# Will this change to a Trainium2 kernel pass its check?

The kernel runs 3 model parts in a row (gemma, jetmoe, whisper) on the 8 cores of one Trainium2 chip. It is written with Tile and Bass and kept as a source tree under src/, which a build step joins into one file. The check builds it, runs it in the instruction-level simulator with the race detector on, and compares the outputs with a reference. The source before the change passes.

## The change

~~~diff
--- a/src/common/ring.py
+++ b/src/common/ring.py
@@ -10,21 +10,21 @@
         return self.ring.holding(self.first, self.first + len(self.sources))
     def load(self, sync):
         ring = self.ring
-        for i, (src, shape) in enumerate(self.sources, self.first):
-            if i >= ring.count:
-                sync.wait_ge(ring.freed, i - ring.count + 1)
-            size = 1
-            for extent in shape:
-                size *= extent
-            dst = ring.slots[i % ring.count][:, 0:size]
-            if len(shape) == 2:
-                dst = dst.rearrange("p (a d) -> p a d", a=shape[0])
-            step = dst.shape[1] // self.parts
-            for at in range(0, dst.shape[1], step):
+        for part in range(self.parts):
+            for i, (src, shape) in enumerate(self.sources, self.first):
+                if i >= ring.count and part == 0:
+                    sync.wait_ge(ring.freed, i - ring.count + 1)
+                size = 1
+                for extent in shape:
+                    size *= extent
+                dst = ring.slots[i % ring.count][:, 0:size]
+                if len(shape) == 2:
+                    dst = dst.rearrange("p (a d) -> p a d", a=shape[0])
                 if self.window and len(ring.dues) >= self.window:
                     sync.wait_ge(*ring.dues[-self.window])
-                sem = ring.due(i)
-                sync.dma_start(out=dst[:, at : at + step], in_=src[:, at : at + step]).then_inc(sem, 16)
+                step = dst.shape[1] // self.parts
+                some = slice(part * step, (part + 1) * step)
+                sync.dma_start(out=dst[:, some], in_=src[:, some]).then_inc(ring.due(i), 16)
 class Ring:
     def __init__(self, sems, count):
         self.count, self.slots = count, []
--- a/src/schedule.py
+++ b/src/schedule.py
@@ -1,6 +1,6 @@
 from src.common.handover import in_place, to_everyone
 from src.common.order import Warm, look_back
-from src.gemma.config import NT
+from src.gemma.config import NG, NT
 from src.gemma.order_attention import attention_half
 from src.gemma.down import output_columns, store as store_gemma
 from src.gemma.plan import place_output
@@ -19,30 +19,30 @@
     background, before_x, cross_half, first_norm, first_residual, mlp_half as whisper_mlp, queries, self_attention,
 )
 from src.whisper.plan import open_exchange, place_first, place_late, place_middle, place_small, place_x
-def early_pieces(j, end, window=1):
+def early_pieces(j, end, parts=1):
     first = len(j.ring.slots)
     add_slots(j, end)
-    load_ring(j, first, end, window=window, parts=4)
+    load_ring(j, first, end, window=2, parts=parts)
 def gemma(g, j):
     attention_half(g)
     place_gates(j)
     load_gates(j)
     first_units(g)
     other_units(g, 1)
-    j.pieces = weight_pieces(j.ins)
-    place_ring(j)
-    early_pieces(j, 2)
     other_units(g, 2)
 def gemma_to_jetmoe(g, j):
     place_output(g)
     j.x = in_place(g.out_all, D_JETMOE)
+    j.pieces = weight_pieces(j.ins)
+    place_ring(j)
+    look_back(g.nc, [g.hid[NT - 1, NG - 1]])
     early_pieces(j, 3)
     down_tile(g, 0)
     first_part(j)
-    early_pieces(j, 5, window=8)
+    early_pieces(j, 5)
     down_tile(g, 1)
     second_part(j)
-    early_pieces(j, EARLY)
+    early_pieces(j, EARLY, parts=4)
     down_tile(g, 2)
     third_part(j)
     down_tile(g, 3, lambda: fourth_part(j))
~~~

## Review

The diff reorders the loop of load in src/common/ring.py, so that parts come outermost and pieces innermost, and moves the early pieces in src/schedule.py. The first question is how ring.due, ring.dues, ring.freed and holding are defined around that hunk, and which semaphore each piece's parts increment.

~~~text
$ cat -n src/common/ring.py | sed -n '1,80p'
1	from dataclasses import dataclass
2	@dataclass
3	class Feed:
4	    ring: "Ring"
5	    first: int
6	    sources: list
7	    window: int = None
8	    parts: int = 1
9	    def listed(self):
10	        return self.ring.holding(self.first, self.first + len(self.sources))
11	    def load(self, sync):
12	        ring = self.ring
13	        for i, (src, shape) in enumerate(self.sources, self.first):
14	            if i >= ring.count:
15	                sync.wait_ge(ring.freed, i - ring.count + 1)
16	            size = 1
17	            for extent in shape:
18	                size *= extent
19	            dst = ring.slots[i % ring.count][:, 0:size]
20	            if len(shape) == 2:
21	                dst = dst.rearrange("p (a d) -> p a d", a=shape[0])
22	            step = dst.shape[1] // self.parts
23	            for at in range(0, dst.shape[1], step):
24	                if self.window and len(ring.dues) >= self.window:
25	                    sync.wait_ge(*ring.dues[-self.window])
26	                sem = ring.due(i)
27	                sync.dma_start(out=dst[:, at : at + step], in_=src[:, at : at + step]).then_inc(sem, 16)
28	class Ring:
29	    def __init__(self, sems, count):
30	        self.count, self.slots = count, []
31	        self.fed = sems.many("fed", count)
32	        self.freed = sems.one("freed")
33	        self.counts = [0] * count
34	        self.dues = []
35	        self.complete = {}
36	    def holding(self, first, end):
37	        return [self.slots[i % self.count] for i in range(first, min(end, first + self.count))]
38	    def feed(self, first, sources, window=None, parts=1):
39	        return Feed(self, first, sources, window, parts)
40	    def due(self, i):
41	        n = i % self.count
42	        self.counts[n] += 16
43	        self.complete[i] = self.fed[n], self.counts[n]
44	        self.dues.append(self.complete[i])
45	        return self.fed[n]
46	    def take(self, engine, i):
47	        engine.wait_ge(*self.complete[i])
48	        return self.slots[i % self.count]
49	class Signals:
50	    def __init__(self):
51	        self.owed = []
52	    def __call__(self, instruction, *sems):
53	        queue = [*self.owed, *sems]
54	        if queue:
55	            instruction.then_inc(queue[0], 1)
56	        self.owed = queue[1:]
57	class Blocks:
58	    def __init__(self, ring, engine, first, count, per_piece):
59	        self.ring, self.engine, self.first, self.per_piece = ring, engine, first, per_piece
60	        self.left, self.pieces = [per_piece] * count, []
61	    def at(self, n, width):
62	        i, at = divmod(n, self.per_piece)
63	        while len(self.pieces) <= i:
64	            self.pieces.append(self.ring.take(self.engine, self.first + len(self.pieces)))
65	        return self.pieces[i][:, at * width : (at + 1) * width]
66	    def used(self, n):
67	        i = n // self.per_piece
68	        self.left[i] -= 1
69	        return [] if self.left[i] else [self.ring.freed]
~~~

Lines 40-45 of src/common/ring.py give each piece one fed semaphore per slot, raised by 16 per part, and complete keeps the last due. Candidate hazards: a feed longer than the ring, a window wait met by other increments, a slot tile placed over live memory. Which callers pass parts or window, and where is load_ring defined?

~~~text
$ grep -rnE 'load_ring|parts=|window=|\.feed\(|early_pieces|place_ring|add_slots|EARLY|weight_pieces|Ring\(|PIECES|\.listed\(|\.load\(' src
src/jetmoe/down.py:6:    COMPLETE, CUT_BANKS, DOWN, DOWN_BANKS, GROUPS, LAST, NF, N_BANKS, N_GROUPS, N_PIECES, PER_BANK, SEND_BEHIND, SUMS, TB,
src/jetmoe/down.py:31:        piece = k.ring.take(k.nc.tensor, 2 * N_PIECES + n)
src/jetmoe/down.py:72:    slots = k.ring.holding(2 * N_PIECES, 2 * N_PIECES + len(DOWN))
src/jetmoe/config.py:27:N_PIECES = ND * F // PIECE
src/jetmoe/config.py:30:EARLY = 7
src/jetmoe/config.py:46:SEND_BEHIND = 2 * N_PIECES + COMPLETE[1]
src/jetmoe/plan.py:31:def place_ring(k):
src/jetmoe/plan.py:32:    k.ring = Ring(k.sems, RING)
src/jetmoe/plan.py:33:def add_slots(k, end):
src/jetmoe/routed.py:5:    BLOCKS_BEFORE, BLOCKS_PER_PIECE, ND, NF, N_BANKS, N_GROUPS, N_PIECES, PER_BANK, SUMS, TB,
src/jetmoe/routed.py:28:        self.blocks = Blocks(k.ring, k.nc.tensor, phase * N_PIECES, N_PIECES, BLOCKS_PER_PIECE)
src/jetmoe/routed.py:69:    slots = k.ring.holding(0, N_PIECES)
src/jetmoe/routed.py:81:    slots = k.ring.holding(N_PIECES, 2 * N_PIECES)
src/jetmoe/loads.py:4:from src.jetmoe.config import DOWN, N_PIECES, OWN, PIECE, QOWN, TB
src/jetmoe/loads.py:11:    k.stream.section("jetmoe_shared", loads, window=(0, 2))
src/jetmoe/loads.py:17:def load_ring(k, first, end, **how):
src/jetmoe/loads.py:18:    k.stream.section(f"ring{first}", [k.ring.feed(first, k.pieces[first:end], **how)])
src/jetmoe/loads.py:23:def weight_pieces(ins):
src/jetmoe/loads.py:27:        pieces += [(v[:, ts(c, PIECE)], (PIECE,)) for c in range(N_PIECES)]
src/whisper/loads.py:25:    k.stream.section("whisper_second", [*keys, full, middle, mem(k, 3), up_bias], after=after, window=(3, 3))
src/schedule.py:9:from src.jetmoe.config import D as D_JETMOE, EARLY, LAST, OWN, RING, TB, batch_columns
src/schedule.py:10:from src.jetmoe.loads import load_gates, load_ring, weight_pieces
src/schedule.py:15:from src.jetmoe.plan import add_slots, place_gates, place_last_bank, place_ring
src/schedule.py:22:def early_pieces(j, end, window=1):
src/schedule.py:24:    add_slots(j, end)
src/schedule.py:25:    load_ring(j, first, end, window=window, parts=4)
src/schedule.py:32:    j.pieces = weight_pieces(j.ins)
src/schedule.py:33:    place_ring(j)
src/schedule.py:34:    early_pieces(j, 2)
src/schedule.py:39:    early_pieces(j, 3)
src/schedule.py:42:    early_pieces(j, 5, window=8)
src/schedule.py:45:    early_pieces(j, EARLY)
src/schedule.py:70:    add_slots(j, RING)
src/schedule.py:71:    load_ring(j, EARLY, RING)
src/schedule.py:78:    load_ring(j, RING, None)
src/gemma/loads.py:32:    k.stream.section("gemma_first", loads, window=(8, 8))
src/common/stream.py:35:    def section(self, name, loads, after=None, window=None):
src/common/stream.py:41:                done.setdefault((self.began, 1), []).extend(load.listed())
src/common/stream.py:51:                    item.load(sync)
src/common/ring.py:38:    def feed(self, first, sources, window=None, parts=1):
~~~

The grep shows parts and window passed to load_ring from early_pieces alone, and load_ring in src/jetmoe/loads.py line 17; lines 71 and 78 of src/schedule.py pass neither. The placement hazard follows from add_slots in src/jetmoe/plan.py line 33. Which addresses do the slots take, and with what count and window?

~~~text
$ cat -n src/jetmoe/plan.py | sed -n '1,75p'
1	from src.common.arena import Space
2	from src.common.ring import Ring
3	from src.common.types import F32, I32, N_CORES, P
4	from src.jetmoe.config import (
5	    BATCHES, CAP, D, DSL, E, FSJ, FSL, IN_SBUF, ND, NF, N_BANKS, OWN, PIECE, RING, T, TB, batch_width,
6	)
7	def place_gates(k):
8	    k.gates = k.map.tile("gates", "gates", [P, TB, E])
9	    k.gT16 = k.map.tile("gates", "gT16", [P, ND])
10	def place_early(k):
11	    m: Space = k.map
12	    k.ws = m.tile("shared", "ws", [P, 2, ND, FSL])
13	    k.wsd = m.tile("shared", "wsd", [P, FSJ, DSL])
14	    k.gates_own = m.tile("early", "gates_own", [OWN, E])
15	    k.lower = m.tile("early", "lower", [P, P])
16	    k.iota1 = m.tile("early", "iota1", [P, CAP], F32)
17	    k.before = m.tile("early", "before", [P, E + 1])
18	    k.pair = m.tile("early", "pair", [P, OWN])
19	    k.is_mine = m.tile("early", "is_mine", [P, E], F32)
20	    k.total = m.tile("early", "total", [P, E])
21	    k.gT = m.tile("early", "gT", [P, ND], F32)
22	    k.pos1 = m.tile("early", "pos1", [P, TB, E], F32)
23	    k.pick = m.tile("early", "pick", [P, TB, CAP])
24	    k.starts = m.tile("early", "starts", [1, E + 1], I32)
25	    k.weigh = m.tile("early", "weigh", [P, 2, OWN])
26	    k.groups = m.tile("early", "groups", [P, N_CORES + 1])
27	    k.limit = m.tile("early", "limit", [N_CORES + 1, 1], F32)
28	    k.flag = m.tile("early", "flag", [1, 1], I32)
29	    k.ssq = m.tile("early", "ssq", [P, TB], F32)
30	    k.rstd = m.tile("early", "rstd", [P, TB], F32)
31	def place_ring(k):
32	    k.ring = Ring(k.sems, RING)
33	def add_slots(k, end):
34	    for n in range(len(k.ring.slots), end):
35	        k.ring.slots.append(k.map.tile(f"slot{n}", f"slot{n}", [P, PIECE]))
36	def place_start(k):
37	    m = k.map
38	    k.xT = m.tile("xT", "xT", [P, ND, T])
39	    k.sx = m.tile("rows", "sx", [P, D])
40	    k.hT = m.tile("rows", "hT", [P, ND, CAP])
41	    k.hsT = m.tile("rows", "hsT", [P, 2, T])
42	    k.s_send = m.tile("rows", "s_send", [P, TB, DSL])
43	    k.slot_rstd = m.tile("rows", "slot_rstd", [P, CAP], F32)
44	    k.hs_last = m.tile("rows", "hs_last", [P, FSL])
45	    k.sg_last = m.tile("rows", "sg_last", [P, FSL], F32)
46	    k.bank = [None, *(m.bank("all", [P, 512], turn=i) for i in range(1, N_BANKS))]
47	def place_last_bank(k):
48	    k.bank[0] = k.map.bank("all", [P, 512])
49	def place_experts(k):
50	    m = k.map
51	    k.hs_all = m.tile("hs_all", "hs_all", [P, FSJ, T])
52	    k.y_recv = [m.tile("arrive", f"y_recv{i}", [P, 2, batch_width(i)]) for i in range(len(BATCHES))]
53	    k.near, k.far = [], []
54	    for i, in_sbuf in enumerate(IN_SBUF):
55	        n, rows = batch_width(i), T - in_sbuf * OWN
56	        k.near.append(m.tile("near", f"near{i}", [P, in_sbuf // 2, n]))
57	        k.far.append([k.nc.dram_tensor(f"far{i}", [rows, n], k.near[i].dtype)] if rows else [])
58	    k.sg = m.tile("sg", "sg", [P, NF, CAP], F32)
59	def place_routed(k):
60	    k.map.free("xT")
61	    k.hid = k.map.tile("routed", "hid", [P, NF, CAP])
62	    k.yw = k.map.tile("routed", "yw", [P, ND, 2, N_CORES, 16])
63	def place_send(k):
64	    k.map.free("shared")
65	    k.y_send = [k.map.tile("send", f"y_send{i}", [P, 2, batch_width(i)]) for i in range(len(BATCHES))]
66	def open_exchange(k, *hand_over):
67	    landing = [k.hs_all, k.sx[0:OWN, :], *k.y_recv, *k.near, *(far for fars in k.far for far in fars), *hand_over]
68	    k.ex = k.net.open(landing, sends=3 + 2 * len(BATCHES) + len(hand_over) * 2, lanes=7)
~~~

The call in src/schedule.py line 25 hands the pieces through load_ring to k.stream.section, as the grep printed for src/jetmoe/loads.py line 18. What does a section wait for before its loads run, how does it use listed(), and on which engine do the loads stand?

~~~text
$ cat -n src/common/stream.py | sed -n '1,80p'
1	from dataclasses import dataclass
2	from src.common.order import start_after
3	from src.common.steps import critical
4	from src.common.types import P
5	N_SEMS = 24
6	@dataclass
7	class Load:
8	    tiles: list
9	    pieces: list
10	def by_partition(ap):
11	    rest = " ".join("abc"[: len(ap.shape) - 1])
12	    return ap.rearrange(f"(p k) {rest} -> p k {rest}", p=P)
13	def by_tile(ap):
14	    rest = " ".join("abc"[: len(ap.shape) - 1])
15	    return ap.rearrange(f"(t p) {rest} -> p t {rest}", p=P)
16	def as_row(ap):
17	    return ap.rearrange("(o n) -> o n", o=1)
18	def in_steps(tile, src, step):
19	    return Load([tile], [(tile[:, i : i + step], src[:, i : i + step]) for i in range(0, tile.shape[1], step)])
20	def whole(tile, src):
21	    return Load([tile], [(tile[:], src)])
22	class Stream:
23	    def __init__(self, tc, sems):
24	        self.tc, self.nc, self.sems = tc, tc.nc, sems
25	        self.turns = sems.many("load", N_SEMS)
26	        self.began = sems.one("stream_began")
27	        self.turn = 0
28	    def _listed(self, load, counts, done):
29	        for dst, src in load.pieces:
30	            sem = self.turns[self.turn % N_SEMS]
31	            self.turn += 1
32	            counts[sem] = counts.get(sem, 0) + 16
33	            done.setdefault((sem, counts[sem]), []).extend(load.tiles)
34	            yield sem, counts[sem], dst, src
35	    def section(self, name, loads, after=None, window=None):
36	        counts, done, queue = {}, {}, []
37	        for load in loads:
38	            if isinstance(load, Load):
39	                queue.extend(self._listed(load, counts, done))
40	            else:
41	                done.setdefault((self.began, 1), []).extend(load.listed())
42	                queue.append(load)
43	        sync, landed = self.nc.sync, []
44	        with critical(self, name, done) as section:
45	            if after is not None:
46	                start_after(self.tc, section, after)
47	            if (self.began, 1) in done:
48	                sync.nop().then_inc(self.began, 1)
49	            for item in queue:
50	                if not isinstance(item, tuple):
51	                    item.load(sync)
52	                    continue
53	                sem, value, dst, src = item
54	                if window and len(landed) >= max(window):
55	                    sync.wait_ge(*landed[-window[1]])
56	                if len(landed) >= N_SEMS:
57	                    sync.wait_ge(*landed[-N_SEMS])
58	                sync.dma_start(out=dst, in_=src).then_inc(sem, 16)
59	                landed.append((sem, value))
60	    def behind(self, pieces, earlier):
61	        for n, (dst, src) in enumerate(pieces):
62	            load = self.nc.sync.dma_start(out=dst, in_=src)
63	            if n == 0:
64	                start_after(self.tc, load.ins, earlier)
65	    def aside(self, engine, pieces):
66	        for dst, src in pieces:
67	            engine.dma_start(out=dst, in_=src)
~~~

The hunks move early_pieces behind other_units and place_output and add look_back on g.hid. What is the full order of placements and sections in src/schedule.py, and what stands between the early pieces before and after the change?

~~~text
$ cat -n src/schedule.py | sed -n '1,80p'
1	from src.common.handover import in_place, to_everyone
2	from src.common.order import Warm, look_back
3	from src.gemma.config import NT
4	from src.gemma.order_attention import attention_half
5	from src.gemma.down import output_columns, store as store_gemma
6	from src.gemma.plan import place_output
7	from src.gemma.order_mlp import down_tile, end as end_gemma, first_units, last_share, other_units
8	from src.jetmoe.combine import store, sum_batch
9	from src.jetmoe.config import D as D_JETMOE, EARLY, LAST, OWN, RING, TB, batch_columns
10	from src.jetmoe.loads import load_gates, load_ring, weight_pieces
11	from src.jetmoe.order import (
12	    begin_start, end, fall_back, first_part, fourth_part, gather, last_rows, last_sums, last_tiles, load_counts,
13	    projections, rows, second_part, shared_tile, third_part, turn_half,
14	)
15	from src.jetmoe.plan import add_slots, place_gates, place_last_bank, place_ring
16	from src.whisper.config import D as D_WHISPER
17	from src.whisper.loads import load_first
18	from src.whisper.order import (
19	    background, before_x, cross_half, first_norm, first_residual, mlp_half as whisper_mlp, queries, self_attention,
20	)
21	from src.whisper.plan import open_exchange, place_first, place_late, place_middle, place_small, place_x
22	def early_pieces(j, end, window=1):
23	    first = len(j.ring.slots)
24	    add_slots(j, end)
25	    load_ring(j, first, end, window=window, parts=4)
26	def gemma(g, j):
27	    attention_half(g)
28	    place_gates(j)
29	    load_gates(j)
30	    first_units(g)
31	    other_units(g, 1)
32	    j.pieces = weight_pieces(j.ins)
33	    place_ring(j)
34	    early_pieces(j, 2)
35	    other_units(g, 2)
36	def gemma_to_jetmoe(g, j):
37	    place_output(g)
38	    j.x = in_place(g.out_all, D_JETMOE)
39	    early_pieces(j, 3)
40	    down_tile(g, 0)
41	    first_part(j)
42	    early_pieces(j, 5, window=8)
43	    down_tile(g, 1)
44	    second_part(j)
45	    early_pieces(j, EARLY)
46	    down_tile(g, 2)
47	    third_part(j)
48	    down_tile(g, 3, lambda: fourth_part(j))
49	    begin_start(j)
50	    turn_half(j, 0, 0)
51	    last_share(g)
52	    gather(j, 0)
53	    output_columns(g, 2)
54	    turn_half(j, 0, 1)
55	    gather(j, 1)
56	    turn_half(j, 1, 0)
57	    output_columns(g, 3)
58	    place_last_bank(j)
59	    turn_half(j, 1, 1)
60	    shared_tile(j, 0)
61	    gather(j, 2)
62	    turn_half(j, 2, 0)
63	    shared_tile(j, 1)
64	    turn_half(j, 2, 1)
65	    load_counts(j)
66	    end_gemma(g)
67	def jetmoe(g, j, w):
68	    store_gemma(g, range(NT - 1))
69	    look_back(g.nc, [g.out_all[NT - 1]])
70	    add_slots(j, RING)
71	    load_ring(j, EARLY, RING)
72	    store_gemma(g, [NT - 1])
73	    last_tiles(j)
74	    g.map.free("rows")
75	    j.map.free("hidden")
76	    fall_back(j)
77	    j.map.free("keep", "temp")
78	    load_ring(j, RING, None)
79	    place_x(w)
80	    projections(j, w.x_landing)
~~~

Line 35 of src/jetmoe/plan.py, in add_slots, puts each slot at a region named slot0 and on; a section in src/common/stream.py lines 35 to 48 lists them under began; lines 71 and 78 of src/schedule.py take one part. Where do the slot regions lie, and where are look_back, critical, g.hid and sync-queue users defined?

~~~text
$ grep -rnE 'slot|look_back|def critical|def start_after|\bhid\b.*(tile|=)|NG\b.*=|NT\b.*=|\"out_all\"' src
src/jetmoe/dispatch.py:37:def slot_scales_prepare(k):
src/jetmoe/dispatch.py:44:def slot_scales(k):
src/jetmoe/dispatch.py:47:    copy(k.nc, DVE, k.slot_rstd[:], out)
src/jetmoe/dispatch.py:51:            k.hT[:, j, :], gather_place(k, j), k.gT[:, j : j + 1], k.slot_rstd[:], ALU.mult, ALU.mult
src/jetmoe/dispatch.py:56:            ignore(k.tc, done, k.squares, "the slots' scales come from the squares already")
src/jetmoe/down.py:9:from src.jetmoe.routed import slots_matmul
src/jetmoe/down.py:14:    b, slot = down_place(blk)
src/jetmoe/down.py:15:    return slots_matmul(
src/jetmoe/down.py:16:        k, SUMS.one(k.bank[b:], slot), w, k.hid[:, fb, :],
src/jetmoe/down.py:17:        first=fb == 0, start=fb == 0 and slot == 0, stop=fb == NF - 1,
src/jetmoe/down.py:72:    slots = k.ring.holding(2 * N_PIECES, 2 * N_PIECES + len(DOWN))
src/jetmoe/down.py:78:        (p.full[3], 1): [k.hid, *slots],
src/jetmoe/config.py:29:RING = 11
src/jetmoe/overflow.py:80:    hid = [m.tile(region, region, [P, HALF, T], BF16) for region in ("dense_a", "dense_b")]
src/jetmoe/route.py:39:def number_slots(k):
src/jetmoe/route.py:70:def load_slots_in_use(k):
src/jetmoe/route.py:71:    (k.n_slots,) = load_values(k, k.starts[0:1, E : E + 1], [PE], 16, CAP, CLAMPED)
src/jetmoe/order.py:8:    evacuate_gathered, evacuate_tile, gather_tile, norm_scale, slot_scales, slot_scales_prepare, sum_squares,
src/jetmoe/order.py:16:    count_routed, load_slots_in_use, load_window_starts, make_tables, number_slots, owner_totals, pick_mine,
src/jetmoe/order.py:21:FETCHING = (PE, DVE, ACT, POOL, SP)
src/jetmoe/order.py:32:    number_slots(k)
src/jetmoe/order.py:62:    load_slots_in_use(k)
src/jetmoe/order.py:71:    slot_scales_prepare(k)
src/jetmoe/order.py:73:    slot_scales(k)
src/jetmoe/order.py:96:    k.map.free(*(f"slot{i}" for i in range(RING)), "sg", "hs_all")
src/jetmoe/plan.py:33:def add_slots(k, end):
src/jetmoe/plan.py:34:    for n in range(len(k.ring.slots), end):
src/jetmoe/plan.py:35:        k.ring.slots.append(k.map.tile(f"slot{n}", f"slot{n}", [P, PIECE]))
src/jetmoe/plan.py:43:    k.slot_rstd = m.tile("rows", "slot_rstd", [P, CAP], F32)
src/jetmoe/plan.py:61:    k.hid = k.map.tile("routed", "hid", [P, NF, CAP])
src/jetmoe/routed.py:18:def slots_matmul(k, out, lhsT, rhs, first, **how):
src/jetmoe/routed.py:35:            b, slot = divmod(f, PER_BANK)
src/jetmoe/routed.py:36:            mm = slots_matmul(
src/jetmoe/routed.py:38:                first=j == 0, start=j == 0 and slot == 0, stop=j == ND - 1,
src/jetmoe/routed.py:41:            if j == ND - 1 and (slot == PER_BANK - 1 or f == NF - 1):
src/jetmoe/routed.py:69:    slots = k.ring.holding(0, N_PIECES)
src/jetmoe/routed.py:70:    used = [k.hsT, k.hs_last, k.sg_last, k.rstd, k.const.ident, k.sg, k.hT, k.gT, k.slot_rstd, *k.bank]
src/jetmoe/routed.py:71:    with critical(k, "gate", {(p.tile3, 4): used + slots}):
src/jetmoe/routed.py:73:        nc.tensor.move_shape([k.shape_reg], [[(1, k.n_slots)]])
src/jetmoe/routed.py:81:    slots = k.ring.holding(N_PIECES, 2 * N_PIECES)
(104 lines in all)
~~~

The printed imports of src/schedule.py line 2 and src/common/stream.py line 2 take look_back and start_after from src/common/order.py. What does look_back make the build do with g.hid at NT-1, NG-1, and does it put an instruction or a wait on an engine?

~~~text
$ cat -n src/common/order.py | sed -n '1,70p'
1	from concourse import mybir
2	from src.common.types import P
3	def run(steps, count=None):
4	    while count is None or count > 0:
5	        try:
6	            next(steps)
7	        except StopIteration:
8	            return
9	        if count is not None:
10	            count -= 1
11	def start_after(tc, what, earlier, reason="keep bulk loads out of the exchange's way"):
12	    data = mybir.DependencyInfo(mybir.DependencyClass.Sync, mybir.DependencyReason.DATA)
13	    tc.add_manual_dep(what, earlier.ins.name, data, reason=reason)
14	def ignore(tc, later, earlier, reason):
15	    for one in earlier:
16	        tc.declare_no_dep(later.ins, one.ins, reason=reason)
17	def look_back(nc, tiles):
18	    nc.sync.keepalive_nop([nc.sync.lower_ap(tile[:]) for tile in tiles])
19	WIDTH = 512
20	def make_zeros(k, region):
21	    zeros = k.map.tile(region, "zeros", [P, WIDTH])
22	    k.nc.vector.memset(zeros[:], 0.0)
23	    return zeros
24	class Warm:
25	    def __init__(self, k, zeros, place=None):
26	        self.k, self.zeros = k, zeros
27	        self.place = place or (lambda bank: k.map.bank(bank, [P, WIDTH]))
28	    def __call__(self, count, bank):
29	        out, zeros = self.place(bank), self.zeros
30	        for _ in range(count):
31	            self.k.nc.tensor.matmul(out[:], zeros[:, 0:P], zeros[:], start=True, stop=True)
32	class Background:
33	    def __init__(self, k, units, needs):
34	        self.k, self.units, self.needs = k, units, needs
35	        self.evacuate, self.pending = None, ""
36	        self.loads = []
37	    def run(self, names, load=True):
38	        for name in names.split():
39	            assert not self.pending or not self.needs(name, self.pending), (name, self.pending)
40	            after = self.units.pop(name)()
41	            self.settle()
42	            self.evacuate, self.pending = after, name
43	            if self.loads and load:
44	                self.k.stream.behind([self.loads.pop(0)], self.k.last)
45	    def settle(self):
46	        if self.evacuate:
47	            self.evacuate()
48	        self.evacuate, self.pending = None, ""
~~~

Lines 17 and 18 of src/common/order.py make look_back a nop on the sync engine that reads the given tiles. The capped listing did not show the offsets of the slot regions or g.hid. What keys and regions does g.hid have in src/gemma, what values have NT and NG, and what is freed or placed there around the moved calls?

~~~text
$ grep -rnE '\bhid\b|^N[GT]\b|\bNG\b|out_all|map\.free|nc\.sync|release' src/gemma
src/gemma/order_mlp.py:9:    k.hid = {}
src/gemma/order_mlp.py:37:    k.ex_hid = k.net.open(k.hid.values(), sends=12, lanes=5)
src/gemma/order_mlp.py:58:            k.ex_hid.release(k.hid_mine[n % len(k.hid_mine)])
src/gemma/order_mlp.py:76:        k.map.free("work")
src/gemma/order_mlp.py:77:    k.map.free(f"hid{t}")
src/gemma/order_mlp.py:79:        k.map.free("wo", "w0", "w1_down")
src/gemma/order_mlp.py:84:    k.map.free("keep", "mine")
src/gemma/down.py:6:from src.gemma.config import COLS, D, NG, ROOT_D
src/gemma/down.py:8:ORDER = [(r, g, j) for some in (range(6), (6, 7)) for g in range(NG) for r in some for j in range(3)]
src/gemma/down.py:11:    pairs = [(k.hid[t, g][:, r, j, :], k.w_down[9 * r + 3 * g + j]) for r, g, j in ORDER]
src/gemma/down.py:21:    k.ex_out.everyone(k.out_all[t][:], own, **slots(1)).wait()
src/gemma/down.py:25:        rows, out = k.out_all[t][:].rearrange("p r c -> p (r c)"), k.out[P * t : P * t + P, :]
src/gemma/config.py:3:NT = 4
src/gemma/config.py:10:NG = 3
src/gemma/mlp.py:46:    k.ex_hid.everyone(k.hid[t, g][:], src[:], **slots(2)).wait()
src/gemma/plan.py:3:from src.gemma.config import COLS, D, FC, HD, KD, NG, NT, T
src/gemma/plan.py:67:        k.map.free(f"hid{t}")
src/gemma/plan.py:68:        k.hid.update({(t, g): k.map.tile(f"hid{t}", f"hid{t}{g}", [P, N_CORES, 3, P]) for g in range(NG)})
src/gemma/plan.py:74:    k.out_all = [m.tile("rows", f"out{t}", [P, N_CORES, COLS]) for t in range(NT)]
src/gemma/plan.py:75:    k.ex_out = k.net.open([k.rows["z"], *k.out_all], sends=8, lanes=8)
src/gemma/loads.py:41:    k.map.free(f"w{g}")
src/gemma/loads.py:46:    k.map.free(old or region)
~~~

The earlier listing for slot and look_back was cut before the memory map, while src/jetmoe/plan.py line 35 names the regions slot0 and on. Which file fixes the offsets of these regions, and which regions named hidden, keep, temp or gates stand beside them?

~~~text
$ grep -rnE 'slot[0-9{]|\"hidden\"|def free|def tile|\"gates\"|Region|region\(' src
src/main.py:9:def tile_stack_gemma_jetmoe_whisper_b_kernel(tc, ins, outs):
src/jetmoe/shared.py:20:    sg = k.map.tile("hidden", f"sg{b}", [P, FSL], F32) if p is None else k.sg_last
src/jetmoe/shared.py:21:    hs = k.map.tile("hidden", f"hs{b}", [P, FSL], BF16) if p is None else k.hs_last
src/jetmoe/order.py:96:    k.map.free(*(f"slot{i}" for i in range(RING)), "sg", "hs_all")
src/jetmoe/plan.py:8:    k.gates = k.map.tile("gates", "gates", [P, TB, E])
src/jetmoe/plan.py:9:    k.gT16 = k.map.tile("gates", "gT16", [P, ND])
src/jetmoe/plan.py:35:        k.ring.slots.append(k.map.tile(f"slot{n}", f"slot{n}", [P, PIECE]))
src/jetmoe/loads.py:6:    loads = [whole(k.gates, by_tile(k.ins["gates"])), whole(k.gT16, by_partition(k.ins["g_m"]))]
src/jetmoe/loads.py:15:        k.nc.scalar, [(k.gates_own[b::TB, :], k.ins["gates"][bass.ds(first + P * b, QOWN), :]) for b in range(TB)]
src/schedule.py:75:    j.map.free("hidden")
src/common/arena.py:25:    def tile(self, layer, region, name, shape, dtype):
src/common/arena.py:40:    def tile(self, region, name, shape, dtype=BF16):
src/common/arena.py:42:    def tiles(self, region, specs):
src/common/arena.py:44:    def free(self, *regions):
src/common/plan.py:27:        "gates": 256,
src/common/plan.py:30:_ALL = {"const": (_end(_GEMMA, "gates"), 1568)}
src/common/plan.py:36:    return {f"slot{i}": span for i, span in enumerate(spans)}
src/common/plan.py:41:    "gates": _GEMMA["gates"],
src/common/plan.py:43:    "hidden": (_GEMMA["h2"][0], 3200),
src/common/plan.py:68:    "w_mid": _on("slot5", 0, 18432),
src/common/plan.py:69:    "w_up": _on("slot7", 0, 18432),
src/common/plan.py:70:    "w_down": _on("slot3", 0, 18432),
src/common/plan.py:71:    "memT": _on("slot9", 0, 16384),
src/common/plan.py:73:    "land": _on("slot0", 0, 16384),
src/common/plan.py:74:    "small": _on("slot2", 0, 8192),
~~~

The grep of the gemma folder gives NT 4 and NG 3, and g.hid keyed (t, g) from src/gemma/plan.py line 68; the second grep points the slot spans to src/common/plan.py lines 27 to 74. On which bytes do slots 0 to 6 lie, and which gemma regions share them?

~~~text
$ cat -n src/common/plan.py | sed -n '1,80p'
1	SBUF_BYTES = 212_832
2	BANK_BYTES = 2048
3	N_BANKS = 8
4	def _stack(base, sizes):
5	    spans = {}
6	    for name, size in sizes.items():
7	        spans[name] = (base, size)
8	        base += size
9	    return spans
10	def _end(spans, name):
11	    return sum(spans[name])
12	_GEMMA = _stack(
13	    0,
14	    {
15	        "hid0": 18432,
16	        "hid1": 18432,
17	        "hid2": 18432,
18	        "hid3": 18432,
19	        "wo": 9216,
20	        "h2": 18432,
21	        "wr": 9216,
22	        "w0": 24576,
23	        "w1": 24576,
24	        "w2": 24576,
25	        "work": 22400,
26	        "keep": 4288,
27	        "gates": 256,
28	    },
29	)
30	_ALL = {"const": (_end(_GEMMA, "gates"), 1568)}
31	_GEMMA["w1_down"] = (_GEMMA["w1"][0], 8064)
32	_GEMMA["rows"] = (_GEMMA["w2"][0], 18432)
33	_GEMMA["mine"] = (_end(_GEMMA, "rows"), 4736)
34	def _slots(*places):
35	    spans = [(_GEMMA[name][0] + offset + 8192 * i, 8192) for name, offset, count in places for i in range(count)]
36	    return {f"slot{i}": span for i, span in enumerate(spans)}
37	_JETMOE = {
38	    **_slots(("w1", 8064, 2), ("wr", 0, 1), ("hid0", 0, 2), ("hid1", 0, 2), ("hid2", 0, 2), ("hid3", 0, 2)),
39	    "shared": (_GEMMA["work"][0], 16896),
40	    "early": (_GEMMA["work"][0] + 16896, 5504),
41	    "gates": _GEMMA["gates"],
42	    "route": (_GEMMA["h2"][0], 4512),
43	    "hidden": (_GEMMA["h2"][0], 3200),
44	    "zeros": (_GEMMA["wr"][0] + 8192, 1024),
45	    "hs_all": (_GEMMA["hid3"][0] + 16384, 11264),
46	    "arrive": (_GEMMA["h2"][0], 8192),
47	    "near": (_GEMMA["h2"][0] + 8192, 10240),
48	    "xT": (_GEMMA["w0"][0], 16384),
49	    "routed": (_GEMMA["w0"][0], 16384),
50	    "rows": (_GEMMA["w0"][0] + 16384, 16256),
51	    "sg": (_GEMMA["rows"][0], 14784),
52	    "temp": (_GEMMA["mine"][0], 3584),
53	    "keep": _GEMMA["keep"],
54	    "send": (_GEMMA["work"][0], 8192),
55	    "dense_a": (_GEMMA["hid3"][0] + 16384, 11264),
56	    "dense_b": (_GEMMA["rows"][0], 11264),
57	    "dense_w": (_GEMMA["h2"][0], 18432),
58	}
59	def _on(name, offset, size):
60	    return (_JETMOE[name][0] + offset, size)
61	_WHISPER = {
62	    "x": (_end(_JETMOE, "temp"), 2560),
63	    "load1": _on("sg", 0, 18432),
64	    "load2": _on("hs_all", 0, 11264),
65	    "load3": _on("shared", 8192, 8704),
66	    "keep": _on("keep", 0, 4288),
67	    "temp": _on("temp", 0, 3584),
68	    "w_mid": _on("slot5", 0, 18432),
69	    "w_up": _on("slot7", 0, 18432),
70	    "w_down": _on("slot3", 0, 18432),
71	    "memT": _on("slot9", 0, 16384),
72	    "kv": _on("routed", 0, 16384),
73	    "land": _on("slot0", 0, 16384),
74	    "small": _on("slot2", 0, 8192),
75	    "residual": _on("early", 0, 5504),
76	    "late1": _on("rows", 0, 12288),
77	    "residual2": _on("rows", 12288, 3968),
78	    "late2": _on("arrive", 0, 8192),
79	}
80	PLAN = {"all": _ALL, "gemma": _GEMMA, "jetmoe": _JETMOE, "whisper": _WHISPER}
~~~

The grep of the gemma folder shows k.map.free of work, hid, wo, w0 and w1_down in src/gemma/order_mlp.py lines 76 to 84, and release of hid_mine at line 58. When is hid (3, 2) sent, which regions are freed at each down_tile, and do they precede the moved early pieces?

~~~text
$ cat -n src/gemma/order_mlp.py | sed -n '1,80p'
1	from src.common.order import run
2	from src.gemma.config import NT
3	from src.gemma.down import down, output_columns
4	from src.gemma.loads import load_down, load_gate_up
5	from src.gemma.mlp import gate_up, gate_up_pipeline, send_hidden
6	from src.gemma.oproj import mlp_input, mlp_scale, residual, share
7	from src.gemma.plan import place_hidden
8	def first_units(k):
9	    k.hid = {}
10	    place_hidden(k, range(3))
11	    s0, s1, s2, s3 = (mlp_scale(k, t) for t in range(NT))
12	    u0, u1, u2, u3 = (gate_up(k, 0, t, t) for t in range(NT))
13	    share(k, 3, "y")
14	    share(k, 1, "x")
15	    run(u0, 1)
16	    residual(k, 2)
17	    run(u0, 1)
18	    share(k, 2, "x")
19	    mlp_input(k, 2)
20	    run(s0, 1)
21	    run(u0, 1)
22	    residual(k, 3)
23	    run(s0)
24	    run(u0)
25	    run(u1, 1)
26	    share(k, 3, "x")
27	    mlp_input(k, 3)
28	    run(u1, 1)
29	    run(s1, 1)
30	    run(u1, 1)
31	    run(s1)
32	    run(u1)
33	    run(u2, 3)
34	    run(s2, 1)
35	    place_hidden(k, (3,))
36	    k.ex.settle()
37	    k.ex_hid = k.net.open(k.hid.values(), sends=12, lanes=5)
38	    load_gate_up(k, 2, None)
39	    load_down(k, "wo", 8)
40	    send_hidden(k, 0, 0, 0)
41	    send_hidden(k, 0, 1, 1)
42	    run(u3, 1)
43	    run(s2)
44	    run(u2)
45	    send_hidden(k, 0, 2, 2)
46	    run(u3, 1)
47	    run(s3, 1)
48	    run(u3, 1)
49	    run(s3)
50	    run(u3)
51	    send_hidden(k, 0, 3, 3)
52	def other_units(k, g):
53	    if g == 1:
54	        load_down(k, "w0", 21)
55	    for t in range(NT):
56	        n = NT * g + t
57	        if n >= len(k.hid_mine):
58	            k.ex_hid.release(k.hid_mine[n % len(k.hid_mine)])
59	        gate_up_pipeline(k, g, t, n)
60	        send_hidden(k, g, t, n)
61	    if g == 1:
62	        load_down(k, "w1_down", 7, "w1")
63	def down_tile(k, t, between=None):
64	    steps = down(k, t)
65	    run(steps, 1)
66	    if t:
67	        share(k, t - 1, "z")
68	    if t > 1:
69	        output_columns(k, t - 2)
70	    if between:
71	        between()
72	    run(steps)
73	    if t == 0:
74	        k.ex_hid.settle()
75	        k.ex.settle()
76	        k.map.free("work")
77	    k.map.free(f"hid{t}")
78	    if t == NT - 1:
79	        k.map.free("wo", "w0", "w1_down")
80	def last_share(k):
~~~

Line 41 of src/common/stream.py marks the slots under began, and line 32 of src/jetmoe/plan.py makes the ring. The parts must divide the first axis of each piece: what are PIECE, the slot spans and the shapes that weight_pieces gives, and where else is ring.freed, ring.fed or ring.complete used?

~~~text
$ grep -rnE 'PIECE|freed|\.fed\b|\.complete|\.dues|\.due\(|ring\.take|began' src
src/jetmoe/down.py:6:    COMPLETE, CUT_BANKS, DOWN, DOWN_BANKS, GROUPS, LAST, NF, N_BANKS, N_GROUPS, N_PIECES, PER_BANK, SEND_BEHIND, SUMS, TB,
src/jetmoe/down.py:31:        piece = k.ring.take(k.nc.tensor, 2 * N_PIECES + n)
src/jetmoe/down.py:40:            p.signal(mm, *(sems + [p.freed] * ((a, c) == order[-1])))
src/jetmoe/down.py:72:    slots = k.ring.holding(2 * N_PIECES, 2 * N_PIECES + len(DOWN))
src/jetmoe/down.py:99:        k.nc.gpsimd.wait_ge(p.freed, SEND_BEHIND)
src/jetmoe/config.py:26:PIECE = 2 * UNIT
src/jetmoe/config.py:27:N_PIECES = ND * F // PIECE
src/jetmoe/config.py:28:BLOCKS_PER_PIECE = PIECE // P
src/jetmoe/config.py:46:SEND_BEHIND = 2 * N_PIECES + COMPLETE[1]
src/jetmoe/plan.py:5:    BATCHES, CAP, D, DSL, E, FSJ, FSL, IN_SBUF, ND, NF, N_BANKS, OWN, PIECE, RING, T, TB, batch_width,
src/jetmoe/plan.py:35:        k.ring.slots.append(k.map.tile(f"slot{n}", f"slot{n}", [P, PIECE]))
src/jetmoe/routed.py:5:    BLOCKS_BEFORE, BLOCKS_PER_PIECE, ND, NF, N_BANKS, N_GROUPS, N_PIECES, PER_BANK, SUMS, TB,
src/jetmoe/routed.py:15:        self.freed = k.ring.freed
src/jetmoe/routed.py:28:        self.blocks = Blocks(k.ring, k.nc.tensor, phase * N_PIECES, N_PIECES, BLOCKS_PER_PIECE)
src/jetmoe/routed.py:69:    slots = k.ring.holding(0, N_PIECES)
src/jetmoe/routed.py:80:    freed_by_act = {(0, PER_BANK * b): lambda b=b: wait(p.gated, b + 1) for b in range(N_BANKS)}
src/jetmoe/routed.py:81:    slots = k.ring.holding(N_PIECES, 2 * N_PIECES)
src/jetmoe/routed.py:84:        Projection(k, p, 1).run([(j, f) for j in range(ND) for f in range(NF)], freed_by_act)
src/jetmoe/loads.py:4:from src.jetmoe.config import DOWN, N_PIECES, OWN, PIECE, QOWN, TB
src/jetmoe/loads.py:27:        pieces += [(v[:, ts(c, PIECE)], (PIECE,)) for c in range(N_PIECES)]
src/common/stream.py:26:        self.began = sems.one("stream_began")
src/common/stream.py:41:                done.setdefault((self.began, 1), []).extend(load.listed())
src/common/stream.py:47:            if (self.began, 1) in done:
src/common/stream.py:48:                sync.nop().then_inc(self.began, 1)
src/common/ring.py:15:                sync.wait_ge(ring.freed, i - ring.count + 1)
src/common/ring.py:24:                if self.window and len(ring.dues) >= self.window:
src/common/ring.py:25:                    sync.wait_ge(*ring.dues[-self.window])
src/common/ring.py:26:                sem = ring.due(i)
src/common/ring.py:31:        self.fed = sems.many("fed", count)
src/common/ring.py:32:        self.freed = sems.one("freed")
src/common/ring.py:34:        self.dues = []
src/common/ring.py:35:        self.complete = {}
src/common/ring.py:43:        self.complete[i] = self.fed[n], self.counts[n]
src/common/ring.py:44:        self.dues.append(self.complete[i])
src/common/ring.py:45:        return self.fed[n]
src/common/ring.py:47:        engine.wait_ge(*self.complete[i])
src/common/ring.py:64:            self.pieces.append(self.ring.take(self.engine, self.first + len(self.pieces)))
src/common/ring.py:69:        return [] if self.left[i] else [self.ring.freed]
~~~

The looks showed slot spans inside w1, wr and the hid regions, of which down_tile frees the hid regions at src/gemma/order_mlp.py line 77, and one first-round piece per fed semaphore in each early load. The value of PIECE and the engines of the hid exchange were not shown. Does the check agree that each wait and placement holds?

## Verdict

1. The change issues parts outermost, sets the early window to 2, splits only pieces 5 and 6, and delays pieces 0 to 2 behind a sync nop on g.hid[3, 2].
2. In a feed longer than RING with several parts, SP would reach the wait on freed for a later piece before it issues the last part of the piece that holds the slot. load_ring(j, RING, None) takes parts=1 (ring.py:38), so its order is unchanged; split pieces 5 and 6 are below RING 11. Closed.
3. Window: dues before the split feed end at pieces 3 and 4. The order is 5, 6, 5, 6, 5, 6, 5, 6; from part 1 on, dues[-2] names the previous part of the same piece, and it is waited for before the next increment of that fed semaphore. Two parts never share one in flight. Closed.
4. complete (ring.py:43) ends at the last part, 64, so take waits for the whole piece. Closed.
5. Memory: slots 0 and 1 start at w1 + 8064, behind w1_down of 8064 bytes, and end at 24448 of 24576. Slot 2 is in wr; slots 3 to 6 are in hid0 and hid1, placed after down_tile 0 and 1 free them. Slots 0 and 1 only move later. Closed between slots and w1_down; the earlier free of wr was not read.
6. The nop follows send_hidden of tile 3, group 2, so no cycle is visible. The exchange code was not read, so this weighs most and stays open. A pass is likely.

Forecast: passes.

## The check

~~~text
tile_stack_gemma_jetmoe_whisper_b.py: 50 modules, 3237 lines
Relative error of output 0 in the simulator: 7.878e-03
Relative error of output 1 in the simulator: 8.921e-03
Relative error of output 2 in the simulator: 1.002e-02
1 passed
~~~

## What the pass rests on

The check passed, which does not show by itself which of steps 1 to 6 it rests on. The window of 2 with two interleaved pieces keeps increments of one fed semaphore apart. Does the library's race detector report a wait value that two DMA increments in flight could meet?

~~~text
$ grep -rnE 'SemaphoreRace|semaphore race|RaceCondition' lib/concourse
(library or docs, not printed)
~~~

The grep shows the detector has SemaphoreRace as a kind of RaceCondition, and points in lib/concourse/race_detector.pyi to lines 41 to 141; it did not show the rule for a wait. What do those lines say of waits, increments and descriptors not proven complete?

~~~text
$ cat -n lib/concourse/race_detector.pyi | sed -n '75,154p'
(library or docs, not printed)
~~~

Those lines say that each listed descriptor adds 1 of a DMA's immediate increment and the issuing sequencer the rest, but do not say when a wait is a race. Do the pages in docs/ say what happens when two DMAs in flight increment one semaphore and a wait names the lower value?

~~~text
$ grep -rnE 'SemaphoreRace|[Ss]emaphore race|in flight.*semaphore|semaphore.*in flight|same semaphore|different increments' docs
(library or docs, not printed)
~~~

Yes: docs/trainium-docs/engines/05-dma-engines.md line 152 says that with two transfers in flight on one semaphore, a wait for the lower count can pass early. The window of 2 equals the two pieces interleaved at src/schedule.py EARLY. Does the detector refuse a window of 3 there?

The window of 2 matches the two pieces, 5 and 6, whose parts alternate. From part 1 on, SP waits for the previous part of the same piece before it issues the next, so one fed semaphore never has two of these parts in flight. With 3, part 1 of piece 5 waits for piece 4 and joins part 0 in flight on fed[5]. Part 1 of piece 6 then waits for fed[5] at 16, a count that increments of both parts can reach. The race detector should stop the run there with a SemaphoreRace on a fed semaphore.

~~~diff
--- a/src/schedule.py
+++ b/src/schedule.py
@@ -22,7 +22,7 @@
 def early_pieces(j, end, parts=1):
     first = len(j.ring.slots)
     add_slots(j, end)
-    load_ring(j, first, end, window=2, parts=parts)
+    load_ring(j, first, end, window=3, parts=parts)
 def gemma(g, j):
     attention_half(g)
     place_gates(j)
~~~

The build succeeds and the run fails with a SemaphoreRace on the sync engine's wait in src/common/ring.py for the fed semaphore of piece 5 at 16, while two of its parts are in flight.

~~~text
tile_stack_gemma_jetmoe_whisper_b.py: 50 modules, 3237 lines
E   concourse.bass_interp.WorkerRaceCondition: Worker process crashed during simulation: 1 (exit code 1), 4 (exit code 1), 8 (exit code 1)
E   Worker 1 raised bass_rust.SemaphoreRace: SP (I-3878) waits for semaphore $176 fed5 >= 16, which can be met by SP (I-3872) (incremented it to 16) and also by SP (I-3876) (incremented it to 32): on hardware the wait may pass after either.
E   (The other workers' errors are in this exception's `raised`, and on stderr.)
1 failed
~~~

## Why

In src/schedule.py, early_pieces sets a window of 2, and src/common/ring.py loads pieces 5 and 6 in four alternating parts each. From part 1 on, ring.dues[-2] is the previous part of the same piece, so its wait comes before the next increment of that fed semaphore; this version passed. With only the window changed to 3, SP waited for fed5 >= 16 while increments to 16 and to 32 could both meet it, and worker 1 raised SemaphoreRace. The runs do not isolate the moved loads, the nop on g.hid[3, 2] or the slot placement. Here a window wait on a partial fed count failed where that semaphore's next part had been issued without a wait for the one before, and held where that wait came first; waits for the whole count issued held too.

Read before the verdict: src/common/ring.py:1-80, src/jetmoe/plan.py:1-75, src/common/stream.py:1-80, src/schedule.py:1-80, src/common/order.py:1-70, src/common/plan.py:1-80, src/gemma/order_mlp.py:1-80.
